# Will this change to a Trainium2 kernel pass its check?

The kernel runs 3 model parts in a row (pe, gru, lumina) on the 8 cores of one Trainium2 chip. It is written with Tile and Bass and kept as a source tree under src/, which a build step joins into one file. The check builds it, runs it in the instruction-level simulator with the race detector on, and compares the outputs with a reference. The source before the change passes.

## The change

~~~diff
--- a/src/pe/attention.py
+++ b/src/pe/attention.py
@@ -66,7 +66,7 @@
 def begin(k, p):
     s = State()
     s.maxes = [call for job in JOBS for call in max_units(k, s, job)]
-    k.pe.after(k.dve, p.turns[1, 1].done)
+    k.pe.after(k.dve, p.turns[1, 0].done)
     k.pe.after(k.pool, p.blank)
     for which in range(2):
         k.pe.after(k.act, p.raw[2, which])
@@ -74,12 +74,16 @@
         s.maxes.pop(0)()
     return s
 def run(k, p, s):
-    k.pe.after(k.dve, p.values[len(CHUNKS) - 1])
+    k.pe.after(k.dve, p.turns[2, 1].done)
     tables.use(k, tables.ATTENTION)
     maxes = s.maxes
     units = [unit for job in JOBS for unit in units_of(job)]
     later = {}
-    for _ in range(9 - 4 + LEAD):
+    for _ in range(9 - 4):
+        maxes.pop(0)()
+    p.rest()
+    k.pe.after(k.dve, p.turns[1, 0].sin)
+    for _ in range(LEAD):
         maxes.pop(0)()
     for i in range(len(units) + 2 + LATER[-1]):
         if i < len(units):
@@ -88,6 +92,7 @@
             maxes.pop(0)()
         if 2 <= i < len(units) + 2:
             job, t, tiles = units[i - 2]
+            k.pe.after(k.dve, p.values[2] if t + tiles > 8 else None)
             value(k, s, job, t, tiles)
             if t + tiles == TILES:
                 later[i + LATER[0]] = lambda job=job: invert(k, s, job)
--- a/src/pe/first.py
+++ b/src/pe/first.py
@@ -34,8 +34,10 @@
             angles.add(k, [(sb.pe_angn[:, a, c[0] : c[0] + c[1]], by_block(out, c)) for a, out in enumerate((sb.pe_cosT, sb.pe_sinT))])
         i = ROTATE.get(t)
         if i is not None:
-            project.turn(k, p, i, CHUNKS[i], angles.copied)
-            project.values(k, p, i, CHUNKS[i], marks[i][2], bias)
+            project.turn(k, p, i, CHUNKS[i], angles.copied, 1)
+            if i < 2:
+                project.turn(k, p, i, CHUNKS[i], angles.copied, 0)
+                project.values(k, p, i, CHUNKS[i], marks[i][2], bias)
         i = PRODUCTS.get(t)
         if i is not None:
             marks[i] = project.products(k, p, i, CHUNKS[i], [(k.act, n.copied[t - 2]), (k.dve, scaled)])
@@ -45,5 +47,10 @@
         if t == 12:
             s = attention.begin(k, p)
     k.norms, p.last, p.angles = n, marks[2][2], angles.copied
+    def rest():
+        k.pe.after(k.act, k.act.n)
+        project.turn(k, p, 2, CHUNKS[2], angles.copied, 0, project.BANK_SPARE)
+        project.values(k, p, 2, CHUNKS[2], marks[2][2], bias)
+    p.rest = rest
     return p, s
 
--- a/src/pe/layer.py
+++ b/src/pe/layer.py
@@ -29,8 +29,6 @@
     for key, out, in_ in (*load.output_weights(k), *load.up_weights(k), *load.down_weights(k)[:4]):
         k.stream.push(key, out, in_)
     projected, s = first.run(k, loads)
-    k.sp.after(k.dve, projected.turns[2, 1].done)
-    load.own_rows(k, loads.own)
     for key, out, in_ in load.down_weights(k)[4:]:
         k.stream.push(key, out, in_, [(k.dve, k.norms.rows[TILES - 1])])
     for key, out, in_ in lumina_load.mod_weights(k)[:1]:
@@ -39,6 +37,8 @@
     k.cols = vectors.turn(k, loads.late, project.BANK_SPARE)
     silu = mod.condition(k, (k.pool, k.cols))
     attention.run(k, projected, s)
+    k.sp.after(k.dve, projected.turns[2, 0].done)
+    load.own_rows(k, loads.own)
     warm(k, attention.BANKS_SCORE[1], 12)
     mod_loads = lumina_load.mod_weights(k)
     k.x.arrived(k.sp, "mix2")
--- a/src/pe/project.py
+++ b/src/pe/project.py
@@ -34,41 +34,40 @@
     _, _, t0, n, _, _ = chunk
     for line, mark in ready:
         k.pe.after(line, mark)
-    marks = []
-    for which, bank in enumerate((BANK_Q, BANK_K)):
+    marks = {}
+    for which, bank in ((1, BANK_K), (0, BANK_Q)):
         ps = sb.bank(bank)[:, 0:n]
         k.pe.after(k.act, s.raw.get((i - 1, which)))
         for c in range(KC):
             inst = nc.tensor.matmul(ps, lhsT=sb.w_qkv[:, which, c], rhs=sb.pe_hT[:, c, t0 : t0 + n], start=(c == 0), stop=(c == KC - 1))
-        marks.append(k.pe.mark(inst))
+        marks[which] = k.pe.mark(inst)
     ps = sb.bank(BANK_V)[:, 0:n]
     k.pe.after(k.dve, s.values.get(i - 1))
     for t in range(n // P):
         for c in range(KC):
             at = t0 + t * P
             inst = nc.tensor.matmul(ps[:, t * P : (t + 1) * P], lhsT=sb.pe_hT[:, c, at : at + P], rhs=sb.w_qkv[:, 2, c], start=(c == 0), stop=(c == KC - 1))
-    marks.append(k.pe.mark(inst))
+    marks[2] = k.pe.mark(inst)
     return marks
 def raw(k, s, i, n, marks):
-    for which, bank in enumerate((BANK_Q, BANK_K)):
+    for which, bank in ((1, BANK_K), (0, BANK_Q)):
         k.act.after(k.pe, marks[which])
         before = s.turns.get((i - 1, which))
         k.act.after(k.dve, before.sin if before else None)
         s.raw[i, which] = k.act.mark(
             k.nc.scalar.activation(out=k.sb.pe_qb[:, which, 0:n], in_=k.sb.bank(bank)[:, 0:n], func=ACT.Identity, bias=k.sb.v_cqk[:, which : which + 1], scale=1.0)
         )
-def turn(k, s, i, chunk, tables):
+def turn(k, s, i, chunk, tables, which, bank=None):
     sb = k.sb
     _, _, t0, n, _, _ = chunk
-    cols = slice(t0, t0 + n)
+    cols, dst = slice(t0, t0 + n), (sb.pe_qa, sb.pe_ka)[which]
     k.dve.after(k.act, tables)
-    for which, dst in enumerate((sb.pe_qa, sb.pe_ka)):
-        outs = [(slice(0, 64), dst[0:64, 0, cols]), (slice(64, 128), dst[0:64, 1, cols])]
-        before = s.turns.get((i - 1, which))
-        s.turns[i, which] = rope.rotate(
-            k, sb.pe_qb[:, which, 0:n], (k.act, s.raw[i, which]), n, sb.pe_cosT[:, cols], sb.pe_sinT[:, cols], BANKS_TURN[which],
-            (k.dve, before.sin if before else None), sb.pe_t1[:, which, 0:n], sb.pe_t2[:, which, 0:n], outs,
-        )
+    outs = [(slice(0, 64), dst[0:64, 0, cols]), (slice(64, 128), dst[0:64, 1, cols])]
+    before = s.turns.get((i - 1, which))
+    s.turns[i, which] = rope.rotate(
+        k, sb.pe_qb[:, which, 0:n], (k.act, s.raw[i, which]), n, sb.pe_cosT[:, cols], sb.pe_sinT[:, cols], BANKS_TURN[which] if bank is None else bank,
+        (k.dve, before.sin if before else None), sb.pe_t1[:, which, 0:n], sb.pe_t2[:, which, 0:n], outs,
+    )
 def values(k, s, i, chunk, mark, bias):
     nc, sb = k.nc, k.sb
     _, _, t0, n, _, _ = chunk
~~~

## Review

The change moves the turn of chunk 2's query half and its values into attention.run. This read asks what src/pe/attention.py does around begin and run, and which marks its maxes, scores and values wait on.

~~~text
$ cat -n src/pe/attention.py | sed -n '1,80p'
1	from src.common import banks, softmax, tables
2	from src.common.names import AXIS, P
3	from src.pe.config import CHUNKS, SCALE, TILES
4	PIECES = ((0, 640), (640, 640))
5	BANKS_MAX, BANKS_SCORE, BANKS_OUT = banks.of("max")[::2], banks.of("score"), banks.of("out")
6	JOBS = [(j, h) for j in range(len(CHUNKS)) for h in range(2)]
7	LEAD = 1
8	LATER = (1, 3)
9	class State:
10	    def __init__(self):
11	        self.max_ring, self.score_ring = softmax.Pass(BANKS_MAX), softmax.Pass(BANKS_SCORE)
12	        self.rows, self.scored, self.weighed, self.inverse, self.divided = {}, {}, {}, {}, {}
13	def max_units(k, s, job):
14	    sb, nc = k.sb, k.nc
15	    j, h = job
16	    _, _, t0, n, _, _ = CHUNKS[j]
17	    tiles = n // P
18	    def unit(t, i):
19	        k0, width = PIECES[i]
20	        softmax.max_unit(k, s.max_ring, sb.pe_qa[:, h, t0 + t * P : t0 + (t + 1) * P], sb.pe_ka[:, h], k0, width, sb.pe_m2[:, h, t, i : i + 1])
21	    def finish():
22	        m = sb.pe_m1[:, h, 0:tiles]
23	        k.dve.after(*s.max_ring.read[s.max_ring.count - 1])
24	        mark = k.dve.mark(nc.vector.reduce_max(out=m, in_=sb.pe_m2[:, h, 0:tiles], axis=AXIS.X))
25	        s.rows[job] = softmax.max_rows(k, m, mark, tiles, s.max_ring, sb.pe_qa[64:65, h, t0 : t0 + n])
26	    return [lambda t=t, i=i: unit(t, i) for i in range(2) for t in range(tiles)] + [finish]
27	def units_of(job):
28	    tiles = 512 // CHUNKS[job[0]][3]
29	    return [(job, t, tiles) for t in range(0, TILES, tiles)]
30	def score(k, s, job, t, tiles):
31	    sb, (j, h) = k.sb, job
32	    _, _, t0, n, _, _ = CHUNKS[j]
33	    probs = (sb.pe_PT0, sb.pe_PT1)[h]
34	    if t == 0:
35	        k.pe.after(k.dve, s.rows[job])
36	    free = (k.pe, s.weighed.get((j - 1, h, t + tiles - 1)))
37	    keys = [sb.pe_ka[:, h, u * P : (u + 1) * P] for u in range(t, t + tiles)]
38	    s.scored[job, t] = softmax.score_unit(k, s.score_ring, sb.pe_qa[:, h, t0 : t0 + n], keys, n, SCALE, probs[:, t : t + tiles, 0:n], free)
39	def value(k, s, job, t, tiles):
40	    sb, (j, h) = k.sb, job
41	    n = CHUNKS[j][3]
42	    probs = (sb.pe_PT0, sb.pe_PT1)[h]
43	    if t == 0:
44	        k.pe.after(k.dve, s.divided.get((j - 1, h)))
45	    for u in range(t, t + tiles):
46	        s.weighed[j, h, u] = softmax.value_unit(k, sb.bank(BANKS_OUT[h])[:, 0:n], sb.pe_va[:, u, h * P : h * P + P], probs[:, u, 0:n], s.scored[job, t], u == 0, u == TILES - 1)
47	def invert(k, s, job):
48	    sb, (j, h) = k.sb, job
49	    n = CHUNKS[j][3]
50	    mine, sums = softmax.halves(h == 1)
51	    k.act.after(k.pe, s.weighed[j, h, TILES - 1])
52	    k.act.after(k.dve, s.divided.get((j - 1, h)))
53	    k.act.chain(softmax.log(k, sb.pe_ln[mine, 0:n], sb.bank(BANKS_OUT[h])[sums, 0:n]))
54	    s.inverse[job] = k.act.mark(softmax.inverse(k, sb.pe_rl[mine, 0:n], sb.pe_ln[mine, 0:n]))
55	def divide(k, s, job):
56	    sb, (j, h) = k.sb, job
57	    _, _, _, n, each, own = CHUNKS[j]
58	    mine = softmax.halves(h == 1)[0]
59	    src = sb.bank(BANKS_OUT[h])[mine, 0:n].rearrange("p (c w) -> p c w", w=each)
60	    rec = sb.pe_rl[mine, 0:n].rearrange("p (c w) -> p c w", w=each)
61	    k.dve.after(k.act, s.inverse[job])
62	    s.divided[job] = k.dve.mark(k.nc.vector.tensor_mul(sb.pe_mix[mine, :, own : own + each], src, rec))
63	    if h == 1:
64	        k.pool.after(k.dve, s.divided[job])
65	        k.x.scatter(f"mix{j}", sb.pe_mixall[:, :, own : own + each], sb.pe_mix[:, :, own : own + each])
66	def begin(k, p):
67	    s = State()
68	    s.maxes = [call for job in JOBS for call in max_units(k, s, job)]
69	    k.pe.after(k.dve, p.turns[1, 1].done)
70	    k.pe.after(k.pool, p.blank)
71	    for which in range(2):
72	        k.pe.after(k.act, p.raw[2, which])
73	    for _ in range(4):
74	        s.maxes.pop(0)()
75	    return s
76	def run(k, p, s):
77	    k.pe.after(k.dve, p.values[len(CHUNKS) - 1])
78	    tables.use(k, tables.ATTENTION)
79	    maxes = s.maxes
80	    units = [unit for job in JOBS for unit in units_of(job)]
~~~

These lines show run waiting at line 77 for the values of the last chunk, and begin emitting four maxes. This read asks in which order first.py emits products, raw, turn, values and attention.begin.

~~~text
$ cat -n src/pe/first.py | sed -n '1,60p'
1	from src.common import banks, rope, tables
2	from src.pe import attention, norm, project
3	from src.pe.config import CHUNKS, TILES, by_block
4	PRODUCTS = {5: 0, 9: 1, 11: 2}
5	ANGLES = {6: 0, 8: 1, 10: 2}
6	ROTATE = {9: 0, 11: 1, 13: 2}
7	IDLE = {2: 10, 3: 3, 4: 3, 5: 3, 10: 2}
8	def blank(k):
9	    nc, sb = k.nc, k.sb
10	    k.pool.chain(nc.gpsimd.memset(sb.pe_va[:, :, 64:192], 1.0))
11	    k.pool.chain(nc.gpsimd.memset(sb.pe_qa[64:128, :, :], 0.0))
12	    return k.pool.chain(nc.gpsimd.memset(sb.pe_ka[64:128, :, :], 1.0))
13	def run(k, loads):
14	    sb = k.sb
15	    n, p, marks = norm.Norm(), project.Chunks(), {}
16	    angles = rope.Tables(sb.pe_angx, project.BANK_SPARE)
17	    tables.use(k, tables.GATES)
18	    loads.consts.done(k.pe)
19	    for t in range(TILES + 4):
20	        if t < TILES:
21	            norm.stats(k, n, t, loads.x[t])
22	            norm.rows(k, n, t)
23	        if 0 <= t - 1 < TILES:
24	            norm.scale(k, n, t - 1)
25	        if 0 <= t - 2 < TILES:
26	            k.pe.after(k.act, angles.copied)
27	            norm.turn(k, n, t - 2, banks.of("tile"), project.BANK_SPARE, IDLE.get(t, 0))
28	        if t == 4:
29	            scaled, bias = project.fold(k, loads.qkv, loads.early)
30	        i = ANGLES.get(t)
31	        if i is not None:
32	            loads.angles.done(k.pool)
33	            c = CHUNKS[i]
34	            angles.add(k, [(sb.pe_angn[:, a, c[0] : c[0] + c[1]], by_block(out, c)) for a, out in enumerate((sb.pe_cosT, sb.pe_sinT))])
35	        i = ROTATE.get(t)
36	        if i is not None:
37	            project.turn(k, p, i, CHUNKS[i], angles.copied)
38	            project.values(k, p, i, CHUNKS[i], marks[i][2], bias)
39	        i = PRODUCTS.get(t)
40	        if i is not None:
41	            marks[i] = project.products(k, p, i, CHUNKS[i], [(k.act, n.copied[t - 2]), (k.dve, scaled)])
42	            project.raw(k, p, i, CHUNKS[i][3], marks[i])
43	        if t == 8:
44	            p.blank = blank(k)
45	        if t == 12:
46	            s = attention.begin(k, p)
47	    k.norms, p.last, p.angles = n, marks[2][2], angles.copied
48	    return p, s
~~~

first.py turns chunk 2 at t=13, after attention.begin at t=12, and uses the spare bank for norms and angles. The banks come from src/common/banks by name. This read asks which bank numbers q, k, pair, v, spare, max, score, out and tile hold.

~~~text
$ cat -n src/common/banks.py | sed -n '1,70p'
1	from src.common.stages import STAGES
2	ROWS = (
3	    ("tile", (0, 1), "start", "qkv", ()),
4	    ("q", (2,), "start", "qkv", ()),
5	    ("k", (3,), "start", "qkv", ()),
6	    ("pair", (4, 5), "start", "qkv", ()),
7	    ("v", (6,), "start", "qkv", ()),
8	    ("spare", (7,), "start", "qkv", ()),
9	    ("max", (0, 1, 2, 3), "qkv", "att", ("tile", "q", "k")),
10	    ("score", (4, 5), "att", "att", ()),
11	    ("out", (6, 7), "att", "att", ()),
12	    ("own", (2, 3), "wo", "wo", ()),
13	    ("wo", (0, 1, 2, 3), "wo", "wo", ("own",)),
14	    ("norm", (4, 5), "wo", "wo", ()),
15	    ("mod", (7,), "wo", "up", ()),
16	    ("warm_wo", (6,), "wo", "wo", ()),
17	    ("up", (0, 1, 2, 3, 6, 7, 4, 5), "up", "up", ("mod",)),
18	    ("down", (0, 1, 2, 3), "down", "down", ()),
19	    ("rows0", (4, 7), "gru_out", "gru_out", ()),
20	    ("gate_a", (0, 1), "gru", "gru", ()),
21	    ("gate_b", (2, 3), "gru", "gru", ()),
22	    ("state", (5, 6), "down", "gru", ()),
23	    ("warm_gru", (7,), "gru", "gru", ()),
24	    ("rows1_late", (0, 1), "gru_out", "gru_out", ()),
25	    ("rows1_early", (3, 4), "l_wo", "l_wo", ()),
26	    ("turn_x", (5,), "gru_out", "l_in", ()),
27	    ("turn_n", (6,), "gru_out", "l_in", ()),
28	    ("angles", (7,), "l_in", "l_in", ()),
29	    ("warm_in", (2,), "l_in", "l_in", ()),
30	    ("pack", (0, 1, 2), "l_qkv", "l_qkv", ()),
31	    ("mean", (3, 4, 5), "l_qkv", "l_qkv", ()),
32	    ("l_v", (6, 7), "l_qkv", "l_qkv", ()),
33	    ("l_score", (0, 1, 2), "l_att", "l_att", ()),
34	    ("l_max", (3, 4, 5), "l_att", "l_att", ()),
35	    ("l_out", (3, 4, 5), "l_att", "l_att", ("l_max",)),
36	    ("l_row", (6,), "l_att", "l_att", ()),
37	    ("warm_att", (7,), "l_att", "l_att", ()),
38	    ("part", (0, 1, 2, 6), "l_wo", "l_wo", ()),
39	    ("sum", (7,), "l_wo", "l_wo", ()),
40	    ("l_norm", (3, 4), "l_wo", "l_wo", ("rows1_early",)),
41	    ("warm_wo2", (5,), "l_wo", "l_wo", ()),
42	    ("gate", (0, 2), "l_ff", "l_ff", ()),
43	    ("gated", (1, 6), "l_ff", "l_ff", ()),
44	    ("part2", (3, 4, 5, 7), "l_down", "l_down", ()),
45	    ("sum2", (0,), "l_down", "l_down", ()),
46	    ("rows2", (1, 2), "l_down", "l_down", ()),
47	)
48	def checked(rows):
49	    stage, table = STAGES.index, {}
50	    for i, (name, banks, first, last, _) in enumerate(rows):
51	        for other, others, a, b, _ in rows[:i]:
52	            meet = stage(first) <= stage(b) and stage(a) <= stage(last) and set(banks) & set(others)
53	            assert not meet or other in rows[i][4], (other, name)
54	        table[name] = banks
55	    return table
56	TABLE = checked(ROWS)
57	def of(name):
58	    banks = TABLE[name]
59	    return banks[0] if len(banks) == 1 else banks
~~~

Banks 6 and 7 serve v, spare and out; banks 4 and 5 serve pair and score. Open hazards: bank 6 (values against out), bank 4, SBUF reuse by the later turn, and the sync queue. What does layer.py emit around attention.run?

~~~text
$ cat -n src/pe/layer.py | sed -n '1,80p'
1	from src.common import banks, consts, tables, vectors
2	from src.common.lines import Batch
3	from src.common.warm import warm
4	from src.gru import layer as gru_layer
5	from src.lumina import layer as lumina_layer
6	from src.lumina import load as lumina_load
7	from src.lumina import mod
8	from src.pe import attention, first, load, mlp, output, project
9	from src.pe.config import TILES
10	class Loads:
11	    def __init__(self, k):
12	        tc = k.tc
13	        self.early, self.late, self.consts, self.qkv = (Batch(tc, n) for n in ("early", "late", "consts", "qkv"))
14	        self.angles, self.own = Batch(tc, "angles"), Batch(tc, "own")
15	        self.x = [Batch(tc, f"x{t}") for t in range(TILES)]
16	def start(k):
17	    loads = Loads(k)
18	    load.x_tiles(k, loads.x)
19	    consts.load(k, loads.consts)
20	    load.projection_weights(k, loads.qkv)
21	    vectors.load_early(k, loads.early)
22	    load.angles(k, loads.angles)
23	    vectors.load_late(k, loads.late)
24	    return loads
25	def run(k):
26	    nc, sb = k.nc, k.sb
27	    loads = start(k)
28	    loads.x[TILES - 1].done(k.sp)
29	    for key, out, in_ in (*load.output_weights(k), *load.up_weights(k), *load.down_weights(k)[:4]):
30	        k.stream.push(key, out, in_)
31	    projected, s = first.run(k, loads)
32	    k.sp.after(k.dve, projected.turns[2, 1].done)
33	    load.own_rows(k, loads.own)
34	    for key, out, in_ in load.down_weights(k)[4:]:
35	        k.stream.push(key, out, in_, [(k.dve, k.norms.rows[TILES - 1])])
36	    for key, out, in_ in lumina_load.mod_weights(k)[:1]:
37	        k.stream.push(key, out, in_, [(k.pe, projected.last)])
38	    k.pe.after(k.act, projected.angles)
39	    k.cols = vectors.turn(k, loads.late, project.BANK_SPARE)
40	    silu = mod.condition(k, (k.pool, k.cols))
41	    attention.run(k, projected, s)
42	    warm(k, attention.BANKS_SCORE[1], 12)
43	    mod_loads = lumina_load.mod_weights(k)
44	    k.x.arrived(k.sp, "mix2")
45	    for (key, out, in_), free in zip(mod_loads[1:3], ((k.pe, s.weighed[2, 1, 9]), (k.dve, s.divided[2, 1]))):
46	        k.stream.push(key, out, in_, [free])
47	    x_mark = output.own_transposed(k, loads.own, (s.max_ring.read[s.max_ring.count - 1],) * 2)
48	    k.stream.push(*mod_loads[3], [(k.dve, x_mark)])
49	    def idle(i):
50	        if i == 0:
51	            k.pe.after(k.dve, s.divided[2, 1])
52	            mod.columns(k, silu, (6, 7))
53	            warm(k, banks.of("warm_wo"), 4)
54	        else:
55	            k.mod = mod.columns(k, silu, (0, 1, 2, 3, 4, 5, 8))
56	            warm(k, banks.of("warm_wo"), 4)
57	    h2 = output.run(k, x_mark, s, idle)
58	    tables.use(k, tables.GELU)
59	    act, x2_mark = mlp.up(k, h2, (mod.BANK, mod.send(k, k.mod, h2)))
60	    tables.use(k, tables.GATES)
61	    for line in (k.act, k.dve):
62	        k.x.departed(line, k.x.sent)
63	    gru_layer.prefetch(k)
64	    lumina_layer.prefetch_early(k)
65	    entry = gru_layer.Entry(k, gru_layer.small_loads(k, [(k.pe, k.wo_done)]))
66	    return mlp.down(k, act, x2_mark, entry.chunk), entry
~~~

layer.py lines 32 to 39 order own_rows, two loops of weight pushes and vectors.turn on bank 7, and line 47 reads the own rows after attention.run. This read asks how after, mark, chain and n are defined on an engine line.

~~~text
$ cat -n src/common/lines.py | sed -n '1,80p'
1	class Line:
2	    def __init__(self, tc, engine, name):
3	        self.e, self.name = engine, name
4	        self.sem = tc.alloc_semaphore(f"line_{name}")
5	        self.n = 0
6	        self.seen = {}
7	    def mark(self, inst):
8	        inst.then_inc(self.sem, 1)
9	        self.n += 1
10	        return self.n
11	    def chain(self, inst):
12	        value = self.mark(inst)
13	        self.after(self, value)
14	        return value
15	    def after(self, line, value):
16	        if value and self.seen.get(line.name, 0) < value:
17	            self.e.wait_ge(line.sem, value)
18	            self.seen[line.name] = value
19	class Batch:
20	    def __init__(self, tc, name):
21	        self.name, self.sem, self.n = name, tc.alloc_semaphore(f"batch_{name}"), 0
22	    def load(self, engine, out, in_):
23	        engine.dma_start(out=out, in_=in_).then_inc(self.sem, 16)
24	        self.n += 16
25	        return self
26	    def done(self, line):
27	        if line.seen.get(self.name, 0) < self.n:
28	            line.e.wait_ge(self.sem, self.n)
29	            line.seen[self.name] = self.n
~~~

lines.py lines 15 to 18 show that after is a one-time wait on a rising count, skipped when an earlier wait was as high, and n is the marks so far. This read asks how rope.py builds rotate and Tables: which engine writes and reads the bank, and what the sin and done marks of a turn stand for.

~~~text
$ cat -n src/common/rope.py | sed -n '1,70p'
1	from src.common.names import ALU, P
2	class Tables:
3	    def __init__(self, wide, bank):
4	        self.wide, self.bank, self.turned, self.copied = wide, bank, 0, 0
5	    def add(self, k, jobs):
6	        nc, sb = k.nc, k.sb
7	        k.pool.after(k.pe, self.turned)
8	        for i, (angles, _) in enumerate(jobs):
9	            n = angles.shape[1]
10	            for h in range(2):
11	                src = angles.unsqueeze(3).broadcast_to([P, n, 32, 2])
12	                spread = k.pool.mark(nc.gpsimd.tensor_copy(self.wide[:, 4 * i : 4 * i + n, h], src))
13	        k.pe.after(k.pool, spread)
14	        k.pe.after(k.act, self.copied)
15	        ps = sb.bank_bf(self.bank)
16	        for i, (angles, _) in enumerate(jobs):
17	            for t in range(angles.shape[1]):
18	                src = self.wide[:, 4 * i + t].rearrange("p h i two -> p (h i two)")
19	                inst = nc.tensor.transpose(ps[:, (4 * i + t) * P : (4 * i + t + 1) * P], src, sb.k_ident[:, :])
20	        self.turned = k.pe.mark(inst)
21	        k.act.after(k.pe, self.turned)
22	        for i, (angles, out) in enumerate(jobs):
23	            cols = ps[:, 4 * i * P : (4 * i + angles.shape[1]) * P]
24	            self.copied = k.act.mark(nc.scalar.copy(out, cols.rearrange("p (t c b) -> p t c b", c=8, b=16)))
25	class Turn:
26	    turned = sin = done = None
27	def rotate(k, raw, raw_mark, n, cos, sin, bank, bank_free, t1, t2, outs):
28	    nc, sb, r = k.nc, k.sb, Turn()
29	    ps = sb.bank(bank)[:, 0:n]
30	    k.pe.after(*raw_mark)
31	    k.pe.after(*bank_free)
32	    r.turned = k.pe.mark(nc.tensor.matmul(ps, lhsT=sb.k_turn[:, :], rhs=raw, start=True, stop=True))
33	    k.dve.after(*raw_mark)
34	    nc.vector.tensor_mul(t1, raw, cos)
35	    k.dve.after(k.pe, r.turned)
36	    r.sin = k.dve.chain(nc.vector.tensor_mul(t2, ps, sin))
37	    for rows, dst in outs:
38	        inst = nc.vector.tensor_tensor(out=dst, in0=t1[rows], in1=t2[rows], op=ALU.add)
39	    r.done = k.dve.mark(inst)
40	    return r
~~~

rope.py lines 30 to 39 put the rotation on PE and the reads on DVE. This read asks which engines read the max and score banks in softmax.py, which decides when value products may enter bank 6.

~~~text
$ cat -n src/common/softmax.py | sed -n '1,80p'
1	from src.common.names import ACT, AXIS, P
2	class Pass:
3	    def __init__(self, banks):
4	        self.banks, self.count, self.written, self.read = banks, 0, {}, {}
5	    def take(self, k):
6	        u = self.count
7	        self.count += 1
8	        if u >= len(self.banks):
9	            k.pe.after(*self.read[u - len(self.banks)])
10	        return u, self.banks[u % len(self.banks)]
11	def max_unit(k, ring, q, keys, k0, n, out):
12	    nc = k.nc
13	    u, bank = ring.take(k)
14	    ps = k.sb.bank(bank, 2)
15	    for at in range(0, n, 512):
16	        m = min(512, n - at)
17	        inst = nc.tensor.matmul(ps[:, at : at + m], lhsT=q, rhs=keys[:, k0 + at : k0 + at + m], start=True, stop=True)
18	    ring.written[u] = k.pe.mark(inst)
19	    k.dve.after(k.pe, ring.written[u])
20	    ring.read[u] = (k.dve, k.dve.mark(nc.vector.reduce_max(out=out, in_=ps[:, 0:n], axis=AXIS.X)))
21	def max_rows(k, m, mark, count, ring, q_row):
22	    nc = k.nc
23	    u, bank = ring.take(k)
24	    ps = k.sb.bank(bank)[64:65, 0 : count * P]
25	    k.pe.after(k.dve, mark)
26	    for i in range(count):
27	        inst = nc.tensor.matmul(ps[:, i * P : (i + 1) * P], lhsT=m[:, i : i + 1], rhs=k.sb.k_minus[:, :], start=True, stop=True)
28	    ring.written[u] = k.pe.mark(inst)
29	    k.dve.after(k.pe, ring.written[u])
30	    ring.read[u] = (k.dve, k.dve.mark(nc.vector.tensor_copy(q_row, ps)))
31	    return ring.read[u][1]
32	def score_unit(k, ring, q, keys, n, scale, probs, probs_free):
33	    nc = k.nc
34	    u, bank = ring.take(k)
35	    ps = k.sb.bank(bank)[:, 0 : len(keys) * n].rearrange("p (t n) -> p t n", n=n)
36	    for t, tile in enumerate(keys):
37	        inst = nc.tensor.matmul(ps[:, t], lhsT=tile, rhs=q, start=True, stop=True)
38	    ring.written[u] = k.pe.mark(inst)
39	    k.act.after(k.pe, ring.written[u])
40	    k.act.after(*probs_free)
41	    ring.read[u] = (k.act, k.act.mark(nc.scalar.activation(out=probs, in_=ps, func=ACT.Exp, scale=scale)))
42	    return ring.read[u][1]
43	def value_unit(k, out, values, probs, probs_mark, first, last):
44	    k.pe.after(k.act, probs_mark)
45	    return k.pe.mark(k.nc.tensor.matmul(out, lhsT=values, rhs=probs, start=first, stop=last))
46	def halves(odd):
47	    return (slice(64, 128), slice(0, 64)) if odd else (slice(0, 64), slice(64, 128))
48	def log(k, out, sums):
49	    return k.nc.scalar.activation(out=out, in_=sums, func=ACT.Ln)
50	def inverse(k, out, logs):
51	    return k.nc.scalar.activation(out=out, in_=logs, func=ACT.Exp, scale=-1.0)
~~~

softmax.py lines 8, 9 and 20 make a max product wait for the DVE read two ring entries back, so the max at i=1 follows a DVE read emitted after the late values. This search asks where the SBUF tiles used by the late turn and values are placed and which others share their bytes.

~~~text
$ grep -rnE 'pe_qb|pe_t1|pe_t2|pe_cosT|pe_sinT|pe_cvb|pe_hT|pe_va|k_turn|pe_PT0|pe_own|pe_xo|pe_m2' src
src/pe/first.py:10:    k.pool.chain(nc.gpsimd.memset(sb.pe_va[:, :, 64:192], 1.0))
src/pe/first.py:34:            angles.add(k, [(sb.pe_angn[:, a, c[0] : c[0] + c[1]], by_block(out, c)) for a, out in enumerate((sb.pe_cosT, sb.pe_sinT))])
src/pe/norm.py:40:    dst = sb.pe_hT[:, :, at : at + n].rearrange("p k (c i b) -> p k i c b", c=8, i=blocks)[:, :, t - first]
src/pe/output.py:13:            nc.tensor.transpose(ps[:, i, 0:P], sb.pe_xo[:, 0, c * P : (c + 1) * P], sb.k_ident[:, :])
src/pe/output.py:14:            inst = nc.tensor.transpose(ps[:, i, P:OWN], sb.pe_xo[0:32, 1, c * P : (c + 1) * P], sb.k_ident[0:32, 0:32])
src/pe/project.py:23:    bias = k.act.mark(nc.scalar.copy(sb.pe_cvb[:, :], pv))
src/pe/project.py:42:            inst = nc.tensor.matmul(ps, lhsT=sb.w_qkv[:, which, c], rhs=sb.pe_hT[:, c, t0 : t0 + n], start=(c == 0), stop=(c == KC - 1))
src/pe/project.py:49:            inst = nc.tensor.matmul(ps[:, t * P : (t + 1) * P], lhsT=sb.pe_hT[:, c, at : at + P], rhs=sb.w_qkv[:, 2, c], start=(c == 0), stop=(c == KC - 1))
src/pe/project.py:58:            k.nc.scalar.activation(out=k.sb.pe_qb[:, which, 0:n], in_=k.sb.bank(bank)[:, 0:n], func=ACT.Identity, bias=k.sb.v_cqk[:, which : which + 1], scale=1.0)
src/pe/project.py:69:            k, sb.pe_qb[:, which, 0:n], (k.act, s.raw[i, which]), n, sb.pe_cosT[:, cols], sb.pe_sinT[:, cols], BANKS_TURN[which],
src/pe/project.py:70:            (k.dve, before.sin if before else None), sb.pe_t1[:, which, 0:n], sb.pe_t2[:, which, 0:n], outs,
src/pe/project.py:80:        add = sb.pe_cvb[:, 64 * h : 64 * h + 64].unsqueeze(1).broadcast_to([P, tiles, 64])
src/pe/project.py:81:        inst = nc.vector.tensor_tensor(out=sb.pe_va[:, a : a + tiles, at : at + 64], in0=ps[:, :, 64 * h : 64 * h + 64], in1=add, op=ALU.add)
src/pe/plan.py:12:    ("pe_hT", A0, (P, 8, 1280), BF, "start", "qkv"),
src/pe/plan.py:14:    ("pe_qb", A0 + 24576, (P, 2, 512), BF, "start", "qkv"),
src/pe/plan.py:15:    ("pe_t1", A0 + 26624, (P, 2, 512), BF, "start", "qkv"),
src/pe/plan.py:16:    ("pe_t2", W_DN + 40960, (P, 2, 512), BF, "start", "qkv"),
src/pe/plan.py:17:    ("pe_cvb", A0 + 28672, (P, P), F32, "start", "qkv"),
src/pe/plan.py:20:    ("pe_va", A0 + 39424, (P, 10, 256), BF, "start", "att"),
src/pe/plan.py:21:    ("pe_cosT", A0 + 44544, (P, 1280), BF, "start", "qkv"),
src/pe/plan.py:22:    ("pe_sinT", A0 + 47104, (P, 1280), BF, "start", "qkv"),
src/pe/plan.py:27:    ("pe_PT0", A0, (P, 10, 512), BF, "att", "att"),
src/pe/plan.py:29:    ("pe_m2", A0 + 20480, (P, 2, 4, 2), F32, "att", "att"),
src/pe/plan.py:34:    ("pe_xo", A0 + 44544, (P, 2, 1024), BF, "att", "att"),
src/pe/attention.py:20:        softmax.max_unit(k, s.max_ring, sb.pe_qa[:, h, t0 + t * P : t0 + (t + 1) * P], sb.pe_ka[:, h], k0, width, sb.pe_m2[:, h, t, i : i + 1])
src/pe/attention.py:24:        mark = k.dve.mark(nc.vector.reduce_max(out=m, in_=sb.pe_m2[:, h, 0:tiles], axis=AXIS.X))
src/pe/attention.py:33:    probs = (sb.pe_PT0, sb.pe_PT1)[h]
src/pe/attention.py:42:    probs = (sb.pe_PT0, sb.pe_PT1)[h]
src/pe/attention.py:46:        s.weighed[j, h, u] = softmax.value_unit(k, sb.bank(BANKS_OUT[h])[:, 0:n], sb.pe_va[:, u, h * P : h * P + P], probs[:, u, 0:n], s.scored[job, t], u == 0, u == TILES - 1)
src/pe/load.py:14:    batch.load(nc.sync, sb.pe_xo[:, 0], mine[0:1, 0:8].squeeze(0))
src/pe/load.py:15:    batch.load(nc.sync, sb.pe_xo[0:32, 1], mine[0:1, 8:10].squeeze(0))
src/common/consts.py:18:    sb.k_ident, sb.k_turn, sb.k_head, sb.k_ones = (sb.k_mats[:, i] for i in range(4))
src/common/rope.py:32:    r.turned = k.pe.mark(nc.tensor.matmul(ps, lhsT=sb.k_turn[:, :], rhs=raw, start=True, stop=True))
~~~

plan.py line 16 puts pe_t2 at W_DN + 40960, while pe_xo shares A0 + 44544 with pe_cosT. This read asks for all offsets and lifetimes in plan.py that can meet pe_t2, pe_qb, pe_t1 and pe_cvb.

~~~text
$ cat -n src/pe/plan.py | sed -n '1,70p'
1	from src.common.names import BF, F32, P
2	W_QKV, W_O, W_UP, W_DN, A0 = 4096, 10240, 26624, 92160, 157696
3	X_TILES = W_DN + 45056
4	DN_HEAD = 16
5	ROWS = (
6	    ("w_qkv", W_QKV, (P, 3, 8, P), BF, "start", "qkv"),
7	    ("w_o", W_O, (P, 8, 1024), BF, "start", "wo"),
8	    ("w_up", W_UP, (P, 8, 8, 512), BF, "start", "up"),
9	    ("w_dn", W_DN, (P, DN_HEAD, 1024), BF, "start", "down"),
10	    ("w_dn_tail", W_DN + DN_HEAD * 2048, (P, 32 - DN_HEAD, 1024), BF, "att", "down"),
11	    ("pe_x", X_TILES, (P, 10, 1024), BF, "start", "qkv"),
12	    ("pe_hT", A0, (P, 8, 1280), BF, "start", "qkv"),
13	    ("pe_hn", W_DN + 32768, (P, 4, 1024), BF, "start", "qkv"),
14	    ("pe_qb", A0 + 24576, (P, 2, 512), BF, "start", "qkv"),
15	    ("pe_t1", A0 + 26624, (P, 2, 512), BF, "start", "qkv"),
16	    ("pe_t2", W_DN + 40960, (P, 2, 512), BF, "start", "qkv"),
17	    ("pe_cvb", A0 + 28672, (P, P), F32, "start", "qkv"),
18	    ("pe_qa", A0 + 29184, (P, 2, 1280), BF, "start", "att"),
19	    ("pe_ka", A0 + 34304, (P, 2, 1280), BF, "start", "att"),
20	    ("pe_va", A0 + 39424, (P, 10, 256), BF, "start", "att"),
21	    ("pe_cosT", A0 + 44544, (P, 1280), BF, "start", "qkv"),
22	    ("pe_sinT", A0 + 47104, (P, 1280), BF, "start", "qkv"),
23	    ("pe_mixall", A0 + 49664, (P, 8, 160), BF, "start", "wo"),
24	    ("v_bqkv", A0 + 53504, (1, 3, P), BF, "start", "qkv"),
25	    ("pe_angn", A0 + 52224, (P, 2, 10, 32), BF, "start", "qkv"),
26	    ("pe_angx", W_DN + 43008, (P, 8, 2, 32, 2), BF, "start", "qkv"),
27	    ("pe_PT0", A0, (P, 10, 512), BF, "att", "att"),
28	    ("pe_PT1", A0 + 10240, (P, 10, 512), BF, "att", "att"),
29	    ("pe_m2", A0 + 20480, (P, 2, 4, 2), F32, "att", "att"),
30	    ("pe_m1", A0 + 20608, (P, 2, 4), BF, "att", "att"),
31	    ("pe_ln", A0 + 20672, (P, 512), F32, "att", "att"),
32	    ("pe_rl", A0 + 22720, (P, 512), F32, "att", "att"),
33	    ("pe_mix", A0 + 24768, (P, 8, 160), BF, "att", "wo"),
34	    ("pe_xo", A0 + 44544, (P, 2, 1024), BF, "att", "att"),
35	    ("pe_xT", A0 + 52224, (P, 8, 160), BF, "att", "wo"),
36	    ("pe_x2", A0, (P, 8, 160), F32, "wo", "down"),
37	    ("pe_x2b", A0 + 5120, (P, 8, 160), BF, "wo", "wo"),
38	    ("pe_c", A0 + 7680, (P, 8, 160), F32, "wo", "wo"),
39	    ("pe_sq", A0 + 12800, (P, 8, 160), BF, "wo", "wo"),
40	    ("pe_h2", A0 + 15360, (P, 8, 160), BF, "wo", "up"),
41	    ("pe_rstd", A0 + 17920, (P, 2, 160), F32, "wo", "wo"),
42	    ("pe_hid", A0 + 29184, (P, 32, 160), BF, "up", "down"),
43	    ("pe_y0", A0 + 19200, (P, 8, 160), BF, "down", "l_wo"),
44	    ("pe_y0n", A0 + 21760, (P, 2, 1024), BF, "down", "gru_out"),
45	)
~~~

plan.py lines 10 and 16 place pe_t2 at bytes 40960 to 43008 of W_DN, inside w_dn_tail, which starts at 16*2048 = 32768. The moved SP wait stood before the pushes of down_weights[4:] in layer.py. This read asks which slices down_weights[4:] loads, and what own_rows loads into pe_xo and on which queue.

~~~text
$ cat -n src/pe/load.py | sed -n '1,45p'
1	from concourse import bass
2	from src.pe.config import TILES
3	from src.pe.plan import DN_HEAD
4	def x_tiles(k, batches):
5	    for t in range(TILES):
6	        batches[t].load(k.nc.sync, k.sb.pe_x[:, t], k.ins["pe_x"][t * 128 : (t + 1) * 128, :])
7	def angles(k, batch):
8	    for i, name in enumerate(("pe_cos", "pe_sin")):
9	        batch.load(k.nc.sync, k.sb.pe_angn[:, i], k.ins[name][:, :].rearrange("(t p) d -> p t d", p=128))
10	def own_rows(k, batch):
11	    nc, sb = k.nc, k.sb
12	    x = k.ins["pe_x"][:, :].rearrange("(i c b) d -> c i b d", c=8, b=16)
13	    mine = x[bass.ds(k.pid, 1)]
14	    batch.load(nc.sync, sb.pe_xo[:, 0], mine[0:1, 0:8].squeeze(0))
15	    batch.load(nc.sync, sb.pe_xo[0:32, 1], mine[0:1, 8:10].squeeze(0))
16	def projection_weights(k, batch):
17	    for i, name in enumerate(("pe_w_q", "pe_w_k", "pe_w_v")):
18	        batch.load(k.nc.scalar, k.sb.w_qkv[:, i], k.ins[name][:, :].rearrange("(p k) n -> p k n", k=8))
19	def output_weights(k):
20	    src = k.ins["pe_w_o"][:, :].rearrange("(k p) n -> p k n", p=128)
21	    return [(f"w_o{i}", k.sb.w_o[:, 4 * i : 4 * i + 4], src[:, 4 * i : 4 * i + 4]) for i in range(2)]
22	def up_weights(k):
23	    src = k.ins["pe_w_up"][:, :].rearrange("(k p) (g n) -> p g k n", p=128, n=512)
24	    return [(f"w_up{g}", k.sb.w_up[:, g], src[:, g]) for g in range(8)]
25	def down_weights(k):
26	    src = k.ins["pe_w_down"][:, :].rearrange("(j p) n -> p j n", p=128)
27	    head = DN_HEAD // 4
28	    out = [(f"w_dn{g}", k.sb.w_dn[:, 4 * g : 4 * g + 4], src[:, 4 * g : 4 * g + 4]) for g in range(head)]
29	    for g in range(head, 8):
30	        at = 4 * g - DN_HEAD
31	        out.append((f"w_dn{g}", k.sb.w_dn_tail[:, at : at + 4], src[:, 4 * g : 4 * g + 4]))
32	    return out
~~~

layer.py line 35 pushes the late down weights with a wait for norms.rows of the last tile. This read asks where norm.py sets rows, and whether that mark comes before or after the turns of chunk 2 on DVE, and who reads pe_hn.

~~~text
$ cat -n src/pe/norm.py | sed -n '1,60p'
1	from src.common import consts
2	from src.common.warm import warm
3	from src.common.names import ALU, P
4	from src.pe.config import CHUNKS, EPS, KC
5	class Norm:
6	    def __init__(self):
7	        self.stats, self.roots, self.rows, self.turned, self.copied = {}, {}, {}, {}, {}
8	def stats(k, s, t, x_batch):
9	    nc, sb, slot = k.nc, k.sb, t % 3
10	    x = sb.pe_x[:, t]
11	    x_batch.done(k.dve)
12	    nc.vector.bn_stats(sb.v_st[:, slot, 0], x[:, 0:512])
13	    m = k.dve.mark(nc.vector.bn_stats(sb.v_st[:, slot, 1], x[:, 512:1024]))
14	    k.dve.after(k.dve, m)
15	    s.stats[t] = k.dve.mark(nc.vector.bn_aggr(sb.v_mv[:, slot], sb.v_st[:, slot].rearrange("p a b -> p (a b)")))
16	def rows(k, s, t):
17	    nc, sb, slot = k.nc, k.sb, t % 3
18	    rs = sb.v_rs[:, slot : slot + 1]
19	    k.pool.after(k.dve, s.stats[t])
20	    k.pool.chain(nc.gpsimd.tensor_scalar_add(rs, sb.v_mv[:, slot, 1:2], EPS))
21	    s.roots[t] = k.pool.mark(consts.inverse_root(k, rs, 1))
22	def scale(k, s, t):
23	    nc, sb, slot = k.nc, k.sb, t % 3
24	    k.dve.after(k.pool, s.roots[t])
25	    k.dve.after(k.dve, s.stats[t])
26	    k.dve.after(k.pe, s.turned.get(t - 4))
27	    s.rows[t] = k.dve.mark(
28	        nc.vector.tensor_scalar(out=sb.pe_hn[:, t % 4], in0=sb.pe_x[:, t], scalar1=sb.v_mv[:, slot, 0:1], scalar2=sb.v_rs[:, slot : slot + 1], op0=ALU.subtract, op1=ALU.mult)
29	    )
30	def turn(k, s, t, banks, spare, idle):
31	    nc, sb, bank = k.nc, k.sb, banks[t % 2]
32	    ps = sb.bank_bf(bank).rearrange("p (k t) -> p k t", k=KC)
33	    warm(k, spare, idle)
34	    k.pe.after(k.dve, s.rows[t])
35	    k.pe.after(k.act, s.copied.get(t - 2))
36	    for c in range(KC):
37	        inst = nc.tensor.transpose(ps[:, c], sb.pe_hn[:, t % 4, c:1024:KC], sb.k_ident[:, :])
38	    s.turned[t] = k.pe.mark(inst)
39	    first, blocks, at, n, _, _ = CHUNKS[min(t // 4, 2)]
40	    dst = sb.pe_hT[:, :, at : at + n].rearrange("p k (c i b) -> p k i c b", c=8, i=blocks)[:, :, t - first]
41	    k.act.after(k.pe, s.turned[t])
42	    s.copied[t] = k.act.mark(nc.scalar.copy(dst, ps.rearrange("p k (c b) -> p k c b", b=16)))
~~~

norms.rows of tile 9 is marked at t=10, before turns[2, 1] at t=13. This search asks whether any other line makes k.sp wait.

~~~text
$ grep -rnE 'k\.sp\b|self\.sp\b|nc\.sync|\(k\.sp|done\(k\.sp' src
src/main.py:17:        self.pool, self.sp = Line(tc, nc.gpsimd, "pool"), Line(tc, nc.sync, "sp")
src/main.py:18:        self.stream, self.x = Stream(tc, self.sp), Exchange(tc, nc)
src/pe/layer.py:28:    loads.x[TILES - 1].done(k.sp)
src/pe/layer.py:32:    k.sp.after(k.dve, projected.turns[2, 1].done)
src/pe/layer.py:44:    k.x.arrived(k.sp, "mix2")
src/pe/load.py:6:        batches[t].load(k.nc.sync, k.sb.pe_x[:, t], k.ins["pe_x"][t * 128 : (t + 1) * 128, :])
src/pe/load.py:9:        batch.load(k.nc.sync, k.sb.pe_angn[:, i], k.ins[name][:, :].rearrange("(t p) d -> p t d", p=128))
src/pe/load.py:14:    batch.load(nc.sync, sb.pe_xo[:, 0], mine[0:1, 0:8].squeeze(0))
src/pe/load.py:15:    batch.load(nc.sync, sb.pe_xo[0:32, 1], mine[0:1, 8:10].squeeze(0))
src/schedule.py:29:        y0.arrived(k, k.sp)
src/schedule.py:36:        y1.arrived(k, k.sp)
src/schedule.py:37:        k.x.arrived(k.sp, "h2")
src/schedule.py:44:        y2.arrived(k, k.sp)
src/common/sections.py:7:    lines = (k.pe, k.act, k.dve, k.pool, k.sp)
src/common/stream.py:4:        self.sp = sp
src/common/stream.py:11:            self.sp.e.wait_ge(self.sems[lane], 16 * (i // LANES))
src/common/stream.py:13:            self.sp.after(line, mark)
src/common/stream.py:14:        self.sp.e.dma_start(out=out, in_=in_).then_inc(self.sems[lane], 16)
src/common/results.py:24:            k.nc.sync.dma_start(out=dst[i], in_=src[i], cond=k.pid < 1, max_dma_last_dim=RUN)
src/common/vectors.py:42:    ins, engine = k.ins, k.nc.sync
src/lumina/layer.py:9:    k.sp.after(k.pe, k.pe.n)
~~~

main.py line 18 builds the stream on k.sp, and push adds a wait for a lane of its own loads (stream.py line 11) and the given marks. Apart from the waits that push adds, the list shows no other SP wait between the x tiles (line 28) and the exchange wait (line 44) of layer.py. The bank hazards close on lines read; the SP order before the down-weight pushes does not.

## Verdict

1. The change defers the query turn and values of chunk 2 into attention.run and moves layer.py lines 32-33 (an SP wait and own_rows) behind attention.run, where the wait is for turns[2, 0].done instead of turns[2, 1].done.
2. Bank 4: turns[2, 1].done is a later DVE mark than turns[1, 0].sin; closed.
3. Bank 6: the max at i=1 waits for the DVE read of the LEAD max (softmax.py lines 8-9, 20), emitted after values[2]; the first value product follows on PE at i=2. pe_va tiles 8 and 9 wait for values[2]; closed.
4. pe_rl and pe_mix over pe_qb and pe_t1: invert waits for products behind values[2], and divide follows on DVE; closed. pe_xo over pe_cosT and pe_sinT waits for turns[2, 0].done; closed.
5. down_weights[4:] go into w_dn_tail, W_DN + 32768 on. w_dn4 covers pe_hn (32768 to 40960); w_dn5, 40960 to 49152, covers pe_t2 (40960 to 43008). The moved SP wait stood before these pushes. Now they wait for stream lanes and norms.rows[9], marked at t=10. The PE transposes of pe_hn at t=11, the key turn at t=13 and the query turn in rest use those bytes later. SP has no other wait there. The loads and these accesses are unordered, so the detector likely reports a data race.

Forecast: data race.

## The check

~~~text
tile_stack_pe_gru_lumina.py: 46 modules, 1826 lines
E   concourse.bass_interp.WorkerRaceCondition: Worker process crashed during simulation: 1 (exit code 1), 2 (exit code 1), 3 (exit code 1), 4 (exit code 1), 5 (exit code 1), 6 (exit code 1), 7 (exit code 1), 8 (exit code 1)
E   Worker 1 raised bass_rust.RaceCondition: Single-core race (core 0)
E   WRITE(timed_kernel/w_dn_tail_120) without proper synchronization with prior op READ(timed_kernel/pe_hn_123) which is PE instruction #227, but this WRITE is only synchronized with PE instructions through #176. The current op is SDMA packets on HWDGE queue of SP (qSPDynamicHW) engines 0,1,2,3,4,5,6,7,8,9,10,11,12,13,14,15 (#41 on engine 0).
E   Prior Instruction I-734 :  PE Matmult out=[dt.bfloat16@psum_banks_set:[[8192, 128], [1, 128]]] in=[dt.bfloat16@timed_kernel/k_mats_101_set:[[512, 128], [1, 128]], dt.bfloat16@timed_kernel/pe_hn_123_set:[[4096, 128], [8, 128]]] start_tensor_calc=True stop_tensor_calc=True is_transpose=True tile_size=(128, 128) tile_position=(0, 0)  layer=timed_kernel
E   Current Instruction I-855 :  SP DMACopy wait:S[line_dve]>=37 out=[dt.bfloat16@timed_kernel/w_dn_tail_120_set:[[16384, 128], [1024, 4], [1, 1024]]] in=[dt.bfloat16@pe_w_down_set+2097152:[[1024, 128], [131072, 4], [1, 1024]]] queue=qSPDynamicHW mode=Copy oob_is_err=True cce_op=AluOpType.bypass single_packet=False ant_dge_precooked=True  update:S[stream_2]+=16 layer=timed_kernel
E   Prior READ AP: PhysicalAccessPattern(ap=[[4096, 128], [8, 128]], offset=0, dtype=dt.bfloat16, dynamic_ap_info=None, memref='timed_kernel/pe_hn_123', memsetref='timed_kernel/pe_hn_123_set', shape_register=None, bass_ap=None)
E   Current WRITE AP: PhysicalAccessPattern(ap=[[16384, 128], [1024, 4], [1, 1024]], offset=0, dtype=dt.bfloat16, dynamic_ap_info=None, memref='timed_kernel/w_dn_tail_120', memsetref='timed_kernel/w_dn_tail_120_set', shape_register=None, bass_ap=None)
E   Shadow view of prior READ:48
E   Shadow view of current WRITE:561
E   Prior Instruction Traceback:
E     File "test_sim_stack_pe_gru_lumina.py", line 1161, in test_tile_stack_pe_gru_lumina
E       _rtest()
E     File "test_sim_stack_pe_gru_lumina.py", line 867, in test_tile_stack_pe_gru_lumina
E       _ret = tile_stack_pe_gru_lumina_kernel(tc, ins, outs)
E     File "src/main.py:35, in tile_stack_pe_gru_lumina_kernel
E       schedule__run(k)
E     File "src/schedule.py:12, in schedule__run
E       schedule__stages(k)
E     File "src/schedule.py:17, in schedule__stages
E       y, entry = pe_layer__run(k)
E     File "src/pe/layer.py:31, in pe_layer__run
E       projected, s = pe_first__run(k, loads)
E     File "src/pe/first.py:27, in pe_first__run
E       pe_norm__turn(k, n, t - 2, common_banks__of("tile"), pe_project__BANK_SPARE, pe_first__IDLE.get(t, 0))
E     File "src/pe/norm.py:37, in pe_norm__turn
E       inst = nc.tensor.transpose(ps[:, c], sb.pe_hn[:, t % 4, c:1024:pe_config__KC], sb.k_ident[:, :])
E   Current Instruction Traceback:
E     File "test_sim_stack_pe_gru_lumina.py", line 1161, in test_tile_stack_pe_gru_lumina
E       _rtest()
E     File "test_sim_stack_pe_gru_lumina.py", line 867, in test_tile_stack_pe_gru_lumina
E       _ret = tile_stack_pe_gru_lumina_kernel(tc, ins, outs)
E     File "src/main.py:35, in tile_stack_pe_gru_lumina_kernel
E       schedule__run(k)
E     File "src/schedule.py:12, in schedule__run
E       schedule__stages(k)
E     File "src/schedule.py:17, in schedule__stages
E       y, entry = pe_layer__run(k)
E     File "src/pe/layer.py:33, in pe_layer__run
E       k.stream.push(key, out, in_, [(k.dve, k.norms.rows[pe_config__TILES - 1])])
E     File "src/common/stream.py:14, in push
E       self.sp.e.dma_start(out=out, in_=in_).then_inc(self.sems[lane], 16)
E   caused by RuntimeError: in instruction I-855: OpDebugInfo(OpDebugInfoData { op_name: None, tensorizer_id: None, filename: Some("tile_stack_pe_gru_lumina.py"), lineno: Some(119), bass_funcname: Some("common_stream__Stream.push"), kernel_name: Some("test_tile_stack_pe_gru_lumina:timed_kernel"), 
E   (The other workers' errors are in this exception's `raised`, and on stderr.)
1 failed
~~~

## Finding the cause

The check names I-855, the w_dn4 load into w_dn_tail, against the transpose read of pe_hn at norm.py line 37, so the lost SP wait decides it. This read asks where arena.py checks bytes and lifetimes, since pe_t2 also lies under w_dn5 and likely must move.

~~~text
$ cat -n src/common/arena.py | sed -n '1,50p'
1	from src.common.names import BF, F32, P
2	from src.common.stages import STAGES
3	FIRST, END = 16512, 229344
4	BANK = 512
5	WIDTH = {BF: 2, F32: 4}
6	def row_bytes(shape, dtype):
7	    n = WIDTH[dtype]
8	    for d in shape[1:]:
9	        n *= d
10	    return n
11	def clash(a, b):
12	    (_, at_a, shape_a, type_a, from_a, to_a), (_, at_b, shape_b, type_b, from_b, to_b) = a, b
13	    bytes_meet = at_a < at_b + row_bytes(shape_b, type_b) and at_b < at_a + row_bytes(shape_a, type_a)
14	    stage = STAGES.index
15	    return bytes_meet and stage(from_a) <= stage(to_b) and stage(from_b) <= stage(to_a)
16	class Arena:
17	    def __init__(self, nc, rows):
18	        self.rows = list(rows)
19	        for i, a in enumerate(self.rows):
20	            assert a[1] % 32 == 0 and FIRST + a[1] + row_bytes(a[2], a[3]) <= END, a
21	            for b in self.rows[:i]:
22	                assert not clash(a, b), (a, b)
23	        self._whole = {}
24	        for name, at, shape, dtype, _, _ in self.rows:
25	            self._whole[name] = nc.alloc_sbuf_tensor_at(name, list(shape), dtype, offset=FIRST + at)
26	            setattr(self, name, self._whole[name])
27	        self._psum = nc.alloc_psum_tensor("psum_banks", [P, 8 * BANK], F32)
28	    def whole(self, names):
29	        shapes = {name: shape for name, _, shape, _, _, _ in self.rows}
30	        return [*(self._whole[n][tuple(slice(None) for _ in shapes[n])] for n in names), self._psum[:, :]]
31	    def bank(self, first, count=1):
32	        return self._psum[:, first * BANK : (first + count) * BANK]
33	    def bank_bf(self, first, count=1):
34	        return self.bank(first, count).bitcast(BF)
~~~

arena.py lines 11 to 22 refuse two tiles whose bytes and stages both meet, so a new place for pe_t2 must be free from start to qkv. This read asks what lumina/plan.py puts near A0 + 20480 and where l_w_mod1 lies.

~~~text
$ cat -n src/lumina/plan.py | sed -n '1,70p'
1	from src.common.names import BF, F32, P
2	from src.pe.plan import A0
3	W0 = 68608
4	V0 = 4096
5	L0, L1 = A0, A0 + 29184 + 18048
6	ROWS = (
7	    ("l_w_qkv", W0, (P, 12, 576), BF, "down", "l_qkv"),
8	    ("l_w_o", W0 + 13824, (P, 2, 1536), BF, "down", "l_wo"),
9	    ("l_w_mod0", A0 + 29184, (P, 12, 640), BF, "wo", "wo"),
10	    ("l_w_mod3", A0 + 44544, (P, 12, 128), BF, "wo", "wo"),
11	    ("l_w_mod1", 4096, (P, 12, 256), BF, "att", "wo"),
12	    ("l_w_mod2", A0 + 20736, (P, 12, 128), BF, "wo", "wo"),
13	    ("l_w_gate", W0 + 47616, (P, 12, 512), BF, "gru", "l_ff"),
14	    ("l_w_up", W0 + 59904, (P, 12, 512), BF, "gru", "l_ff"),
15	    ("l_w_down", W0 + 72192, (P, 4, 1536), BF, "gru", "l_down"),
16	    ("l_silu", 3264, (P, 12), BF, "start", "wo"),
17	    ("l_modown", 3296, (P, 9), F32, "start", "gru"),
18	    ("l_mod", 3360, (P, 8, 9), F32, "start", "end"),
19	    ("l_g1", 3648, (P, 12), F32, "start", "end"),
20	    ("l_g2", 3712, (P, 12), F32, "start", "end"),
21	    ("l_th", 3776, (P, 12), F32, "start", "gru"),
22	    ("l_c0", 3872, (P, 12), F32, "start", "gru"),
23	    ("l_n", L0, (P, 768), BF, "l_in", "l_in"),
24	    ("l_nT", L0 + 1536, (P, 6, 32), BF, "l_in", "l_in"),
25	    ("l_nall", L0 + 7680, (P, 8, 6, 32), BF, "up", "l_in"),
26	    ("l_xT", L1, (P, 6, 32), BF, "l_in", "l_wo"),
27	    ("l_angx", W0 + 84480, (P, 8, 2, 32, 2), BF, "gru", "l_in"),
28	    ("l_angn", W0 + 86528, (P, 2, 2, 32), BF, "gru", "l_in"),
29	    ("l_cosT", W0 + 86784, (P, 256), BF, "gru", "l_qkv"),
30	    ("l_sinT", W0 + 87296, (P, 256), BF, "gru", "l_qkv"),
31	    ("l_recv", V0, (P, 8, 384), BF, "l_in", "l_down"),
32	    ("l_h2all", V0 + 6144, (P, 8, 12, 32), BF, "l_in", "l_ff"),
33	    ("l_hT", V0 + 12288, (P, 12, 256), BF, "l_in", "l_qkv"),
34	    ("l_sq", V0 + 18432, (P, 3, 256), BF, "l_qkv", "l_qkv"),
35	    ("l_rs", V0 + 19968, (P, 3, 256), F32, "l_qkv", "l_qkv"),
36	    ("l_ln", V0 + 23040, (P, 3, 256), F32, "l_qkv", "l_qkv"),
37	    ("l_qg", V0 + 26112, (P, 3, 256), BF, "l_qkv", "l_qkv"),
38	    ("l_t1", V0 + 27648, (P, 3, 256), BF, "l_qkv", "l_qkv"),
39	    ("l_t2", V0 + 29184, (P, 3, 256), BF, "l_qkv", "l_qkv"),
40	    ("l_qa", V0 + 30720, (P, 3, 256), BF, "l_in", "l_att"),
41	    ("l_ka", V0 + 32256, (P, 3, 256), BF, "l_in", "l_att"),
42	    ("l_va", V0 + 33792, (P, 2, 3, 128), BF, "l_in", "l_att"),
43	    ("l_PT", V0 + 35328, (P, 3, 2, 256), BF, "l_att", "l_att"),
44	    ("l_lnr", V0 + 38400, (P, 2, 256), F32, "l_att", "l_att"),
45	    ("l_rl", V0 + 40448, (P, 2, 256), F32, "l_att", "l_att"),
46	    ("l_m2", V0 + 42496, (P, 6), BF, "l_att", "l_att"),
47	    ("l_mix", V0 + 42528, (P, 2, 256), BF, "l_att", "l_wo"),
48	    ("l_send", V0 + 43552, (P, 8, 12, 32), BF, "l_wo", "l_down"),
49	    ("l_x2", V0 + 18432, (P, 12, 32), F32, "l_wo", "l_down"),
50	    ("l_x2b", V0 + 19968, (P, 12, 32), BF, "l_wo", "l_wo"),
51	    ("l_c", V0 + 20736, (P, 12, 32), F32, "l_wo", "l_wo"),
52	    ("l_sq2", V0 + 22272, (P, 12, 32), BF, "l_wo", "l_wo"),
53	    ("l_rstd", V0 + 23040, (P, 2, 32), F32, "l_wo", "l_wo"),
54	    ("l_h2", V0 + 23296, (P, 12, 32), BF, "l_wo", "l_wo"),
55	    ("l_hid", V0 + 24064, (P, 4, 256), BF, "l_ff", "l_down"),
56	    ("l_sg", V0 + 26112, (P, 2, 256), F32, "l_ff", "l_ff"),
57	    ("l_c2", V0 + 28160, (P, 12, 32), F32, "l_down", "l_down"),
58	    ("l_y", V0 + 29696, (P, 12, 32), BF, "l_down", "end"),
59	    ("l_yn", V0 + 30464, (32, 1536), BF, "l_down", "end"),
60	)
61	MIDDLE_USE = (
62	    "k_mats", "k_eps", "pe_y0", "g_w_o", "g_hC", "g_b_o", "g_y1", "l_mod", "l_g2", "l_recv", "l_x2", "l_xT", "l_x2b", "l_c", "l_sq2", "l_rstd",
63	    "l_h2", "l_h2all",
64	)
65	TAIL_USE = (
66	    "k_mats", "l_mod", "l_recv", "l_x2", "l_h2all", "l_w_gate", "l_w_up", "l_w_down", "l_sg", "l_hid", "l_send", "l_c2", "l_y", "l_yn",
67	)
~~~

This search asks for every row in src/ whose lifetime begins at start, qkv or att, with its offset, to see which bytes are free for pe_t2.

~~~text
$ grep -rnE '"(start|qkv|att)", "[a-z_]+"\)|^STAGES|FIRST_ROW|= [0-9]+$' src
src/pe/config.py:4:HEAD = 64
src/pe/config.py:7:SLOTS = 16
src/pe/plan.py:4:DN_HEAD = 16
src/pe/plan.py:6:    ("w_qkv", W_QKV, (P, 3, 8, P), BF, "start", "qkv"),
src/pe/plan.py:7:    ("w_o", W_O, (P, 8, 1024), BF, "start", "wo"),
src/pe/plan.py:8:    ("w_up", W_UP, (P, 8, 8, 512), BF, "start", "up"),
src/pe/plan.py:9:    ("w_dn", W_DN, (P, DN_HEAD, 1024), BF, "start", "down"),
src/pe/plan.py:10:    ("w_dn_tail", W_DN + DN_HEAD * 2048, (P, 32 - DN_HEAD, 1024), BF, "att", "down"),
src/pe/plan.py:11:    ("pe_x", X_TILES, (P, 10, 1024), BF, "start", "qkv"),
src/pe/plan.py:12:    ("pe_hT", A0, (P, 8, 1280), BF, "start", "qkv"),
src/pe/plan.py:13:    ("pe_hn", W_DN + 32768, (P, 4, 1024), BF, "start", "qkv"),
src/pe/plan.py:14:    ("pe_qb", A0 + 24576, (P, 2, 512), BF, "start", "qkv"),
src/pe/plan.py:15:    ("pe_t1", A0 + 26624, (P, 2, 512), BF, "start", "qkv"),
src/pe/plan.py:16:    ("pe_t2", W_DN + 40960, (P, 2, 512), BF, "start", "qkv"),
src/pe/plan.py:17:    ("pe_cvb", A0 + 28672, (P, P), F32, "start", "qkv"),
src/pe/plan.py:18:    ("pe_qa", A0 + 29184, (P, 2, 1280), BF, "start", "att"),
src/pe/plan.py:19:    ("pe_ka", A0 + 34304, (P, 2, 1280), BF, "start", "att"),
src/pe/plan.py:20:    ("pe_va", A0 + 39424, (P, 10, 256), BF, "start", "att"),
src/pe/plan.py:21:    ("pe_cosT", A0 + 44544, (P, 1280), BF, "start", "qkv"),
src/pe/plan.py:22:    ("pe_sinT", A0 + 47104, (P, 1280), BF, "start", "qkv"),
src/pe/plan.py:23:    ("pe_mixall", A0 + 49664, (P, 8, 160), BF, "start", "wo"),
src/pe/plan.py:24:    ("v_bqkv", A0 + 53504, (1, 3, P), BF, "start", "qkv"),
src/pe/plan.py:25:    ("pe_angn", A0 + 52224, (P, 2, 10, 32), BF, "start", "qkv"),
src/pe/plan.py:26:    ("pe_angx", W_DN + 43008, (P, 8, 2, 32, 2), BF, "start", "qkv"),
src/pe/plan.py:27:    ("pe_PT0", A0, (P, 10, 512), BF, "att", "att"),
src/pe/plan.py:28:    ("pe_PT1", A0 + 10240, (P, 10, 512), BF, "att", "att"),
src/pe/plan.py:29:    ("pe_m2", A0 + 20480, (P, 2, 4, 2), F32, "att", "att"),
src/pe/plan.py:30:    ("pe_m1", A0 + 20608, (P, 2, 4), BF, "att", "att"),
src/pe/plan.py:31:    ("pe_ln", A0 + 20672, (P, 512), F32, "att", "att"),
src/pe/plan.py:32:    ("pe_rl", A0 + 22720, (P, 512), F32, "att", "att"),
src/pe/plan.py:33:    ("pe_mix", A0 + 24768, (P, 8, 160), BF, "att", "wo"),
src/pe/plan.py:34:    ("pe_xo", A0 + 44544, (P, 2, 1024), BF, "att", "att"),
src/pe/plan.py:35:    ("pe_xT", A0 + 52224, (P, 8, 160), BF, "att", "wo"),
src/pe/attention.py:7:LEAD = 1
src/gru/config.py:3:KC = 6
src/gru/config.py:4:FIRST_BLOCK = 4
src/gru/plan.py:3:W0 = 4096
src/common/stages.py:1:STAGES = ("start", "qkv", "att", "wo", "up", "down", "gru", "gru_out", "l_in", "l_qkv", "l_att", "l_wo", "l_ff", "l_down", "end")
src/common/arena.py:4:BANK = 512
src/common/lines.py:5:        self.n = 0
(76 lines in all)
~~~

This search asks which slices lumina_load.mod_weights returns first, since that push follows the down weights on SP and stood behind the moved wait too.

~~~text
$ grep -rnE 'mod_weights|l_w_mod' src
src/pe/layer.py:34:    for key, out, in_ in lumina_load.mod_weights(k)[:1]:
src/pe/layer.py:43:    mod_loads = lumina_load.mod_weights(k)
src/lumina/plan.py:9:    ("l_w_mod0", A0 + 29184, (P, 12, 640), BF, "wo", "wo"),
src/lumina/plan.py:10:    ("l_w_mod3", A0 + 44544, (P, 12, 128), BF, "wo", "wo"),
src/lumina/plan.py:11:    ("l_w_mod1", 4096, (P, 12, 256), BF, "att", "wo"),
src/lumina/plan.py:12:    ("l_w_mod2", A0 + 20736, (P, 12, 128), BF, "wo", "wo"),
src/lumina/mod.py:19:    w, key, at = {5: (sb.l_w_mod2, "l_mod2", 0), 6: (sb.l_w_mod1, "l_mod0", 0), 7: (sb.l_w_mod1, "l_mod0", 1), 8: (sb.l_w_mod3, "l_mod3", 0)}.get(
src/lumina/mod.py:20:        j, (sb.l_w_mod0, "l_mod1", j)
src/lumina/load.py:11:def mod_weights(k):
src/lumina/load.py:13:    parts = ((sb.l_w_mod1, 768, 256), (sb.l_w_mod0, 0, 640), (sb.l_w_mod2, 640, 128), (sb.l_w_mod3, 1024, 128))
~~~

l_w_mod1 lies at 4096 over w_qkv, covered by p.last, and plan.py shows no qkv row from A0 + 20480 to 24576, yet the row list was cut at 40 of 76 lines. Which rows do the common vectors and constants place, at which offsets?

~~~text
$ grep -rnE '^ +\(?\(?"(v|k)_[a-z0-9_]+", |ROWS|A0' src/common
src/common/banks.py:2:ROWS = (
src/common/banks.py:56:TABLE = checked(ROWS)
src/common/consts.py:4:ROWS = (
src/common/consts.py:5:    ("k_mats", 0, (P, 4, P), BF, "start", "end"),
src/common/consts.py:6:    ("k_minus", 1024, (P, P), BF, "start", "end"),
src/common/consts.py:7:    ("k_neghalf", 3200, (P, 1), F32, "start", "end"),
src/common/consts.py:8:    ("k_eps", 3232, (P, 4), F32, "start", "end"),
src/common/vectors.py:15:ROWS = (
src/common/vectors.py:16:    ("v_rows", 1792, (P, P), BF, "start", "att"),
src/common/vectors.py:17:    ("v_cols", 2048, (P, P), F32, "start", "end"),
src/common/vectors.py:18:    ("v_bols", 2560, (P, 8), F32, "start", "end"),
src/common/vectors.py:19:    ("v_bdls", 2592, (P, 8), F32, "start", "end"),
src/common/vectors.py:20:    ("v_ba", 2624, (P, 8), BF, "start", "end"),
src/common/vectors.py:21:    ("v_ga", 1536, (P, 8), BF, "start", "end"),
src/common/vectors.py:22:    ("v_gaf", 1568, (P, 8), F32, "start", "end"),
src/common/vectors.py:23:    ("v_cqk", 2656, (P, 2), F32, "start", "end"),
src/common/vectors.py:24:    ("v_st", 1600, (P, 3, 2, 6), F32, "start", "end"),
src/common/vectors.py:25:    ("v_mv", 1760, (P, 3, 2), F32, "start", "end"),
src/common/vectors.py:26:    ("v_rs", 3840, (P, 3), F32, "start", "end"),
~~~

This search asks which rows of gru/plan.py are alive at start, qkv or att, and their offsets against A0 + 20480 to 24576 (178176 to 182272).

~~~text
$ grep -rnE '"(start|qkv|att)", "|A0|W0 =' src/gru
src/gru/plan.py:2:from src.pe.plan import A0
src/gru/plan.py:3:W0 = 4096
src/gru/plan.py:4:G0 = A0 + 29184 + 10240
src/gru/plan.py:15:    ("g_r", A0 + 25856, (P, 192), F32, "gru", "gru"),
src/gru/plan.py:16:    ("g_z", A0 + 26624, (P, 192), F32, "gru", "gru"),
src/gru/plan.py:17:    ("g_xn", A0 + 34688, (P, 2, 192), F32, "gru", "gru"),
src/gru/plan.py:18:    ("g_u", A0 + 28160, (P, 192), F32, "gru", "gru"),
src/gru/plan.py:19:    ("g_t", A0 + 28928, (P, 192), F32, "gru", "gru"),
src/gru/plan.py:20:    ("g_n", A0 + 29696, (P, 192), F32, "gru", "gru"),
src/gru/plan.py:21:    ("g_hC", A0 + 33536, (P, 6, 6, 16), BF, "gru", "l_wo"),
src/gru/plan.py:22:    ("g_y1", A0 + 30464, (P, 2, 768), BF, "gru", "l_wo"),
~~~

gru/plan.py shows no row at start, qkv or att, and the common rows lie at or below byte 3840. plan.py gives A0 + 20480 to 24576 to att rows, free until qkv ends. Does restoring the SP wait and moving pe_t2 there pass?

The message names I-855, the SP load into w_dn_tail (first of layer.py line 33), against the PE transpose of pe_hn at norm.py line 37. The change dropped the SP wait for turns[2, 1].done before those pushes; the one after attention.run is for turns[2, 0].done. The load then waits for DVE 37, norms.rows[9], which covers PE through 176 against the read at 227. The read at offset 0 is in slot 0 of pe_hn: tile 8, transposed at t=10 after rows[9] is marked. The restored wait covers it: the key turn follows raw[2, 1], which follows products on PE after that transpose. It cannot cover pe_t2, 40960 to 43008 of W_DN inside w_dn5, since the query turn is now emitted after the pushes. At A0 + 22528 to 24576 it meets pe_ln and pe_rl, first written by invert behind products that wait for values[2].

~~~diff
--- a/src/pe/layer.py
+++ b/src/pe/layer.py
@@ -29,6 +29,7 @@
     for key, out, in_ in (*load.output_weights(k), *load.up_weights(k), *load.down_weights(k)[:4]):
         k.stream.push(key, out, in_)
     projected, s = first.run(k, loads)
+    k.sp.after(k.dve, projected.turns[2, 1].done)
     for key, out, in_ in load.down_weights(k)[4:]:
         k.stream.push(key, out, in_, [(k.dve, k.norms.rows[TILES - 1])])
     for key, out, in_ in lumina_load.mod_weights(k)[:1]:
--- a/src/pe/plan.py
+++ b/src/pe/plan.py
@@ -13,7 +13,7 @@
     ("pe_hn", W_DN + 32768, (P, 4, 1024), BF, "start", "qkv"),
     ("pe_qb", A0 + 24576, (P, 2, 512), BF, "start", "qkv"),
     ("pe_t1", A0 + 26624, (P, 2, 512), BF, "start", "qkv"),
-    ("pe_t2", W_DN + 40960, (P, 2, 512), BF, "start", "qkv"),
+    ("pe_t2", A0 + 22528, (P, 2, 512), BF, "start", "qkv"),
     ("pe_cvb", A0 + 28672, (P, P), F32, "start", "qkv"),
     ("pe_qa", A0 + 29184, (P, 2, 1280), BF, "start", "att"),
     ("pe_ka", A0 + 34304, (P, 2, 1280), BF, "start", "att"),
~~~

The check likely passes. The late down-weight loads follow the key turn of chunk 2, and the late query turn keeps its scratch outside w_dn_tail. The query turn and values stay deferred, and own_rows stays behind attention.run.

~~~text
tile_stack_pe_gru_lumina.py: 46 modules, 1827 lines
Relative error of output 0 in the simulator: 2.944e-03
Relative error of output 1 in the simulator: 3.911e-03
Relative error of output 2 in the simulator: 4.374e-03
1 passed
~~~

The fix was run again with one part left out at a time (lines of the changed kernel):
- src/pe/layer.py:32: needed; without it: E   concourse.bass_interp.WorkerRaceCondition: Worker process crashed during simulation: 1 (exit code 1), 2 (exit code 1), 3 (exit code 1), 4 (exit code 1), 5 (exit code 1), 6 (exit code 1), 7 (exit c
- src/pe/plan.py:16: needed; without it: E   concourse.bass_interp.WorkerRaceCondition: Worker process crashed during simulation: 1 (exit code 1), 2 (exit code 1), 3 (exit code 1), 4 (exit code 1), 5 (exit code 1), 6 (exit code 1), 7 (exit c

## Why

In src/pe/layer.py the SP wait for turns[2, 1].done stood before own_rows and the later pushes of down_weights[4:]. The change dropped it; own_rows, behind attention.run, got a wait for turns[2, 0].done. The w_dn4 load into w_dn_tail then waited on line_dve for 37, norms.rows[9], which ordered it after PE instructions through 176, and the run reported a RaceCondition against the transpose of pe_hn, PE instruction 227. The deferred query turn also wrote pe_t2, under w_dn5. With the wait restored and pe_t2 moved the check passed; leaving out either part raced again, though those shortened messages name no tile. In this kernel the w_dn_tail loads held where SP first waited for a turn that ended the uses of the bytes beneath them, and raced where that wait was missing or the deferred turn kept its scratch there.

Read before the verdict: src/pe/attention.py:1-80, src/pe/first.py:1-60, src/common/banks.py:1-70, src/pe/layer.py:1-80, src/common/lines.py:1-80, src/common/rope.py:1-70, src/common/softmax.py:1-80, src/pe/plan.py:1-70, src/pe/load.py:1-45, src/pe/norm.py:1-60.
